# Will this change to a Trainium2 kernel pass its check?

The kernel runs 3 model parts in a row (gpt2xl, stablelm, starcoder3) on the 8 cores of one Trainium2 chip. It is written with Tile and Bass and kept as a source tree under src/, which a build step joins into one file. The check builds it, runs it in the instruction-level simulator with the race detector on, and compares the outputs with a reference. The source before the change passes.

## The change

~~~diff
--- a/src/common/gemm.py
+++ b/src/common/gemm.py
@@ -13,13 +13,11 @@
         if t.tensor.name not in seen:
             seen.add(t.tensor.name)
             s.last(m.pe, t)
-def twins(m, s, rows, cols, bank, pairs, *ready, late=(None, None)):
+def twins(m, s, rows, cols, bank, pairs, *ready):
     parts = [bank.f32[a:a + rows, 0:cols] for a in (0, 64)]
     m.pe.wait(*ready, *bank.freed)
     n = len(pairs)
     for k, (lhsT, rhs) in enumerate(pairs):
-        if k == late[0]:
-            m.pe.wait(late[1])
         inst = m.nc.tensor.matmul(parts[k % 2], lhsT, rhs, start=k < 2, stop=k >= n - 2, tile_position=(0, 64 * (k % 2)))
     mark = m.pe.tick(inst)
     _listed(m, s, [bank], pairs)
--- a/src/common/tables.py
+++ b/src/common/tables.py
@@ -6,12 +6,12 @@
     m.mask_kq = p("mask_kq", "K", 512, [128, 128])
     m.ones = p("ones", "K", 768, [128, 128])
     m.cols1 = p("cols1", "K", 1024, [128, 64], F32)
-    m.cols2 = p("cols2", "K", 1280, [128, 80], F32)
+    m.cols2 = p("cols2", "K", 1280, [128, 32], F32)
     m.pick = p("pick", "K", 4032, [128, 112])
     m.minus_half = p("minus_half", "K", 1792, [128, 1], F32)
     m.zeros = p("zeros", "K", 1600, [128, 64])
     m.warm = p("warm", "K", 1728, [128, 1], F32)
-    m.stage2 = p("stage2", "H", 768, [80, 128])
+    m.stage2 = p("stage2", "H", 768, [32, 128])
     m.silu_free = [(), ()]
     m.y0all = [m.nc.dram_tensor(f"y0all{n}", [8, rows, 1600], BF16)[:, :, :] for n, rows in enumerate((32, 64))]
     m.y1all = m.nc.dram_tensor("y1all", [256, 2048], BF16)[:, :]
--- a/src/gpt2xl/vectors.py
+++ b/src/gpt2xl/vectors.py
@@ -20,9 +20,11 @@
     parts[-1:] = [(m.stage1c[32:33, a:a + 32], i["gpt2xl_b_up"][768:800][None, :]) for a in range(0, 128, 32)]
     m.stream.load(s, m.stage1c, parts)
     parts = []
-    for name, at, n in (("stablelm_g_m", 0, 2048), ("stablelm_b_m", 16, 2048), ("starcoder3_g_a", 32, 3072), ("starcoder3_b_a", 56, 3072)):
+    for name, at, n in (("stablelm_g_m", 0, 2048), ("stablelm_b_m", 16, 2048)):
         parts += row_parts(m.stage2, i[name], at, n)
     m.stream.load(s, m.stage2, parts)
+    for dst, name in ((m.gain3, "g_a"), (m.bias3, "b_a")):
+        m.stream.load(s, dst, [(dst, i["starcoder3_" + name].rearrange("(p k) -> p k", k=24))])
     for dst, name in ((m.cosb, "cos"), (m.sinb, "sin")):
         m.stream.load(s, dst, [(dst, i["starcoder3_" + name][0:1, :].to_broadcast([72, 64]))])
 def row_parts(stage, v, at, n):
--- a/src/schedule.py
+++ b/src/schedule.py
@@ -94,8 +94,7 @@
     exchanges.send_y0(m, x, 1)
 def stablelm_rest(m):
     with section(m, "hidden_b") as s:
-        names = ((m.w3[:, :, 0:384], "w_q"), (m.w3[:, :, 384:416], "w_k"), (m.w3[:, :, 416:448], "w_v"))
-        weights(m, s, [(t, "starcoder3_" + name) for t, name in names])
+        project3.load(m, s)
         wide = lambda name: m.ins["starcoder3_" + name][None, :].partition_broadcast(24)
         m.stream.load(s, m.b3w, [(m.b3w[:, a:a + n], wide(name)) for a, name, n in ((0, "b_q", 384), (384, "b_k", 32), (416, "b_v", 32))])
         m.stream.load(s, m.bo3w, [(m.bo3w, wide("b_o"))])
@@ -116,6 +115,7 @@
         s.last(m.act, m.warm, m.minus_half)
         for n in range(2):
             down2.short_chunks(m, s, n, m.bank[4 + 2 * n:6 + 2 * n])
+        project3.key_value_weights(m, s)
     down2.scatter(m, x, 1)
 def starcoder3(m, x):
     stablelm_rest(m)
@@ -160,7 +160,7 @@
     front.run(m)
     with section(m, "vectors") as s:
         consts.turned(m, s, m.stage1c, m.cols1, 30, 33, m.bank[6])
-        consts.turned(m, s, m.stage2, m.cols2, 0, 80, m.bank[7])
+        consts.turned(m, s, m.stage2, m.cols2, 0, 32, m.bank[7])
     phase(m, 5, [m.mixown, m.K24, m.V24], gpt2xl_attention)
     phase(m, 3, m.h2T, gpt2xl_middle)
     gpt2xl_up(m)
--- a/src/starcoder3/enter.py
+++ b/src/starcoder3/enter.py
@@ -32,30 +32,28 @@
     s.last(m.dve, m.x3, m.st3)
     return mark
 def centre(m, s, mark):
-    root, _ = norm.scales(m, s, m.mv3, c.EPS, norm.aggregate(m, s, m.st3, m.mv3, 4, mark, again=2), bias=False)
-    ready = norm.centred(m, s, m.dve, m.xhat3, m.x3[:, 0:2048], m.mv3, root)
-    m.pool.wait(ready)
+    root, mark = norm.scales(m, s, m.mv3, c.EPS, norm.aggregate(m, s, m.st3, m.mv3, 4, mark, again=2))
+    ready = (norm.centred(m, s, m.dve, m.xhat3[:, 0:2048], m.x3[:, 0:2048], m.mv3, root),
+             norm.centred(m, s, m.act, m.xhat3[:, 2048:3072], m.x3[:, 0:1024], m.mv3, mark))
+    m.pool.wait(*ready)
     whole = m.pool.tick(m.nc.gpsimd.tensor_copy(m.x3[:, 2048:3072], m.x3[:, 0:1024]))
     s.last(m.pool, m.x3)
     m.stream.load(s, m.x3own, [(m.x3own, m.x3[:, bass.ds(m.pid * 384, 384)])], whole, reads=(m.x3,))
     return ready
 def turn(m, s, ready, bank):
     nc = m.nc
-    ps = bank.bf16[:, 0:384].rearrange("p (k t) -> p k t", k=16)
-    m.pe.wait(ready, *bank.freed)
-    for k in range(16):
-        inst = nc.tensor.transpose(ps[:, k, :], m.xhat3[:, 128 * k:128 * k + 128], m.ident[0:24, 0:24])
+    ps = bank.bf16[:, 0:576].rearrange("p (k t) -> p k t", k=24)
+    xhat = m.xhat3.rearrange("t (p k) -> t k p", k=24)
+    m.pe.wait(*ready, *bank.freed)
+    for k in range(24):
+        inst = nc.tensor.transpose(ps[:, k, :], xhat[:, k, :], m.ident[0:24, 0:24])
     m.dve.wait(m.pe.tick(inst))
     s.last(m.pe, m.xhat3, m.ident, bank.f32)
-    marks = []
-    for part, k, n in zip(m.h3T, (0, 16), (16, 8)):
-        gain, bias = (m.cols2[:, a + k:a + k + n].unsqueeze(2).to_broadcast([128, n, 24]) for a in (32, 56))
-        tmp = m.gained3[:, k:k + n, :]
-        mark = m.dve.tick(nc.vector.tensor_tensor(tmp, ps[:, 0:n, :], gain, ALU.mult))
-        m.dve.wait(mark)
-        marks.append(m.dve.tick(nc.vector.tensor_tensor(part, tmp, bias, ALU.add)))
-        s.last(m.dve, part)
+    gain, bias = (t.unsqueeze(2).to_broadcast([128, 24, 24]) for t in (m.gain3, m.bias3))
+    mark = m.dve.tick(nc.vector.tensor_tensor(m.gained3, ps, gain, ALU.mult))
     bank.freed = (mark,)
-    s.last(m.dve, bank.f32, m.gained3, m.cols2)
-    return marks
+    m.dve.wait(mark)
+    mark = m.dve.tick(nc.vector.tensor_tensor(m.h3T, m.gained3, bias, ALU.add))
+    s.last(m.dve, bank.f32, m.gained3, m.h3T, m.gain3, m.bias3)
+    return mark
 
--- a/src/starcoder3/plan.py
+++ b/src/starcoder3/plan.py
@@ -12,13 +12,16 @@
     m.p8 = [p(f"p8{n}", "D", 4096 + 2048 * n, [64, 1024]) for n in range(2)]
     m.y2 = p("y2", "E", 0, [24, 8, 384])
     m.x3 = p("x3", "D", 8192, [24, c.D])
-    m.xhat3 = p("xhat3", "D", 14336, [24, 2048])
+    m.xhat3 = p("xhat3", "F", 0, [24, c.D])
+    m.w3s = p("w3s", "F", 6144, [128, 2, c.KT, 32])
+    m.gain3 = p("gain3", "K", 1408, [128, c.KT])
+    m.bias3 = p("bias3", "K", 1472, [128, c.KT])
     m.y3 = p("y3", "D", 0, [24, 384])
     m.x3own = p("x3own", "D", 1024, [24, 384])
     m.q3low = p("q3low", "H", 3712, [24, 448], F32)
     m.y3low = p("y3low", "H", 3712, [24, 384], F32)
     m.mixc = p("mixc", "D", 18432, [128, 24, 24])
-    m.h3T = [p(f"h3T{i}", "G", 8192 + 768 * i, [128, n, 24]) for i, n in enumerate((16, 8))]
+    m.h3T = p("h3T", "G", 8192, [128, c.KT, 24])
     m.q3 = p("q3", "B", 0, [24, 448], F32)
     m.q72 = p("q72", "H", 0, [72, 128], F32)
     m.kn = p("kn", "H", 512, [3, 256], F32)
--- a/src/starcoder3/project.py
+++ b/src/starcoder3/project.py
@@ -1,8 +1,17 @@
 from src.common import gemm
 from src.starcoder3 import config as c
+def load(m, s):
+    w_q, w_k, w_v = (m.ins["starcoder3_" + n].rearrange("(p k) n -> p k n", k=24) for n in ("w_q", "w_k", "w_v"))
+    m.stream.load(s, m.w3s, [(m.w3s[:, 0], w_k), (m.w3s[:, 1], w_v)])
+    m.stream.load(s, m.w3, [(m.w3[:, :, 0:384], w_q)])
+def key_value_weights(m, s):
+    m.pool.settle()
+    for i in range(2):
+        m.pool.tick(m.nc.gpsimd.tensor_copy(m.w3[:, :, 384 + 32 * i:416 + 32 * i], m.w3s[:, i]))
+    s.last(m.pool, m.w3, m.w3s)
 def run(m, s, ready, bank):
-    pairs = [(m.ident[0:24, 0:24], m.b3w)] + [(m.h3T[k // 16][:, k % 16, :], m.w3[:, k, :]) for k in range(c.KT)]
-    (low, high), mark = gemm.twins(m, s, 24, 448, bank, pairs, ready[0], late=(17, ready[1]))
+    pairs = [(m.ident[0:24, 0:24], m.b3w)] + [(m.h3T[:, k, :], m.w3[:, k, :]) for k in range(c.KT)]
+    (low, high), mark = gemm.twins(m, s, 24, 448, bank, pairs, ready)
     gemm.summed(m, s, m.q3, low, high, m.q3low, mark, bank)
 def scatter(m, x):
     x.scatter(m.q72, m.q3[:, 0:384].rearrange("t (h e) -> t h e", h=3), "R (S t) h e -> S (R t h) e")
~~~

## Review

The diff is the starting point: it loads the key and value weights into a new staging tile m.w3s (w_q still goes straight to m.w3), adds key_value_weights on the pool engine after down2.short_chunks, and drops the late wait. Which sections and calls surround the hunks in src/schedule.py, and in what order do hidden_b, the new copies and project3.run come?

~~~text
$ cat -n src/schedule.py | sed -n '84,163p'
84	    exchanges.send_y0(m, x, 0)
85	    block(m, x, 4, high)
86	    exchanges.store_y0(m, 0)
87	    block(m, x, 5, low)
88	def stablelm_up(m, x):
89	    with section(m, "hidden_a") as s:
90	        for f in range(3):
91	            hidden2.run(m, s, f, m.bank[4 + 2 * (f % 2):6 + 2 * (f % 2)])
92	    with section(m, "finish_b") as s:
93	        finish.run(m, s, (2, 3, 4, 5), m.bank[0:4], c1.CHUNKS)
94	    exchanges.send_y0(m, x, 1)
95	def stablelm_rest(m):
96	    with section(m, "hidden_b") as s:
97	        names = ((m.w3[:, :, 0:384], "w_q"), (m.w3[:, :, 384:416], "w_k"), (m.w3[:, :, 416:448], "w_v"))
98	        weights(m, s, [(t, "starcoder3_" + name) for t, name in names])
99	        wide = lambda name: m.ins["starcoder3_" + name][None, :].partition_broadcast(24)
100	        m.stream.load(s, m.b3w, [(m.b3w[:, a:a + n], wide(name)) for a, name, n in ((0, "b_q", 384), (384, "b_k", 32), (416, "b_v", 32))])
101	        m.stream.load(s, m.bo3w, [(m.bo3w, wide("b_o"))])
102	        for f in range(3, c2.FT):
103	            hidden2.run(m, s, f, m.bank[4 + 2 * (f % 2):6 + 2 * (f % 2)])
104	        down2.pad(m, s)
105	def stablelm_down(m, x):
106	    for n in range(4):
107	        with section(m, f"down2_{n}") as s:
108	            if not n:
109	                weights(m, s, [(m.wo3, "starcoder3_w_o")])
110	            down2.chunk(m, s, n, m.bank[n])
111	        if n % 2:
112	            enter3.gather_parts(m, x, n // 2)
113	    down2.scatter(m, x, 0)
114	    with section(m, "down2_4") as s:
115	        m.act.tick(m.nc.scalar.activation(m.warm, m.minus_half, mybir.ActivationFunctionType.Exp))
116	        s.last(m.act, m.warm, m.minus_half)
117	        for n in range(2):
118	            down2.short_chunks(m, s, n, m.bank[4 + 2 * n:6 + 2 * n])
119	    down2.scatter(m, x, 1)
120	def starcoder3(m, x):
121	    stablelm_rest(m)
122	    stablelm_down(m, x)
123	    with section(m, "project3") as s:
124	        warm.keep(m, s, m.bank[7], 8)
125	        ready = enter3.centre(m, s, enter3.rows(m, s, m.bank[0:4]))
126	        warm.keep(m, s, m.bank[7], 6)
127	        h3 = enter3.turn(m, s, ready, m.bank[0])
128	        warm.keep(m, s, m.bank[7], 5)
129	        project3.run(m, s, h3, m.bank[1])
130	    project3.scatter(m, x)
131	    with section(m, "finish2") as s:
132	        for n in range(2):
133	            down2.finish(m, s, n, m.bank[2 + 2 * n:4 + 2 * n])
134	    down2.send(m, x)
135	    with section(m, "scores3") as s:
136	        past, new = m.bank[1:3], m.bank[3]
137	        turned = rotary3.key(m, s)
138	        views, marks = scores3.past_scores(m, s, rotary3.query(m, s, m.bank[0]), past)
139	        new_mark = scores3.new_scores(m, s, rotary3.key_columns(m, s, m.bank[4], turned), new)
140	        m.sp.wait(new_mark)
141	    exchanges.store_y0(m, 1)
142	    with section(m, "values3") as s:
143	        mark = scores3.minus_max(m, s, views, marks, new_mark, new, past, m.bank[0])
144	        marks = scores3.exponentials(m, s, views, mark, new, past)
145	        values3.run(m, s, marks, m.bank[4], m.bank[5])
146	        warm.keep(m, s, m.bank[7], 12)
147	    values3.gather(m, x)
148	    with section(m, "output3") as s:
149	        m.sp.wait(output3.run(m, s, m.bank[6]))
150	    down2.store(m)
151	    output3.send(m, x)
152	def phase(m, sems, outs, *stages):
153	    with exchange.opened(m, outs, sems) as cc:
154	        x = exchange.Phase(m, cc)
155	        for stage in stages:
156	            stage(m, x)
157	        assert x.used == sems
158	def run(m):
159	    prologue(m)
160	    front.run(m)
161	    with section(m, "vectors") as s:
162	        consts.turned(m, s, m.stage1c, m.cols1, 30, 33, m.bank[6])
163	        consts.turned(m, s, m.stage2, m.cols2, 0, 80, m.bank[7])
~~~

The lines show m.w3 loaded in hidden_b (97-98) and project3.run at 129; the diff puts the new pool copies at the end of down2_4 (after 118). Open hazards: bytes of w3s, xhat3, gain3 and bias3 shared with live tiles, copies racing the w3 load or the matmuls, and a blocked pool or stream. What does src/starcoder3/plan.py, from the diff, place in areas B, D, F, G, H and K?

~~~text
$ cat -n src/starcoder3/plan.py | sed -n '1,60p'
1	from src.common.arena import F32
2	from src.starcoder3 import config as c
3	def place(m):
4	    p = m.arena.place
5	    m.KT3 = p("KT3", "A", 24576, [128, c.PAIRS, c.NJ, 128])
6	    m.Kn = p("Kn", "E", 0, [128, c.PAIRS, c.NJ, 128])
7	    m.V3 = p("V3", "E", 0, [128, c.PAIRS, c.NJ, 128])
8	    m.y0odd = p("y0odd", "B", 16896, [64, 1600])
9	    m.w3 = p("w3", "B", 20800, [128, c.KT, 448])
10	    m.wo3 = p("wo3", "C", 0, [128, c.KT, 384])
11	    m.p16 = [p(f"p16{n}", "D", 2048 * n, [128, 1024]) for n in range(2)]
12	    m.p8 = [p(f"p8{n}", "D", 4096 + 2048 * n, [64, 1024]) for n in range(2)]
13	    m.y2 = p("y2", "E", 0, [24, 8, 384])
14	    m.x3 = p("x3", "D", 8192, [24, c.D])
15	    m.xhat3 = p("xhat3", "D", 14336, [24, 2048])
16	    m.y3 = p("y3", "D", 0, [24, 384])
17	    m.x3own = p("x3own", "D", 1024, [24, 384])
18	    m.q3low = p("q3low", "H", 3712, [24, 448], F32)
19	    m.y3low = p("y3low", "H", 3712, [24, 384], F32)
20	    m.mixc = p("mixc", "D", 18432, [128, 24, 24])
21	    m.h3T = [p(f"h3T{i}", "G", 8192 + 768 * i, [128, n, 24]) for i, n in enumerate((16, 8))]
22	    m.q3 = p("q3", "B", 0, [24, 448], F32)
23	    m.q72 = p("q72", "H", 0, [72, 128], F32)
24	    m.kn = p("kn", "H", 512, [3, 256], F32)
25	    m.vn = p("vn", "H", 1536, [3, 256], F32)
26	    m.vnb = p("vnb", "B", 4352, [3, 256])
27	    m.turn = [p(f"turn{i}", "B", 4864 + 512 * i, [72, 128], F32) for i in range(2)]
28	    m.turn += [p(f"turn{i}", "D", i * 1024, [3, 256], F32) for i in (2, 3)]
29	    m.qr = p("qr", "B", 5888, [72, 128])
30	    m.kr = p("kr", "B", 6144, [3, 256])
31	    m.qT3 = p("qT3", "B", 6656, [128, 72])
32	    m.kT3 = p("kT3", "B", 6816, [128, 2, 3])
33	    m.mx3 = [p(f"mx3{i}", "B", 6848 + 160 * i, [128, 72]) for i in range(3)]
34	    m.snb = p("snb", "B", 7328, [3, 72])
35	    m.diag = p("diag", "B", 7488, [72, 72])
36	    m.neg72 = p("neg72", "B", 7648, [72, 1], F32)
37	    m.bo3w = p("bo3w", "B", 7680, [24, 384])
38	    m.P3 = p("P3", "G", 0, [128, c.NJ, c.NS])
39	    m.pnew = p("pnew", "G", 1600, [3, 72])
40	    m.mixT3 = p("mixT3", "G", 1792, [128, 72])
41	    m.rs = p("rs", "G", 1984, [128, 72], F32)
42	    m.mixall = p("mixall", "H", 2560, [128, 8, 72])
43	    m.b3w = p("b3w", "F", 17792, [24, 448])
44	    m.gained3 = p("gained3", "D", 4096, [128, c.KT, 24], F32)
45	    m.mv3 = p("mv3", "K", 2272, [24, 4], F32)
46	    m.cosb = p("cosb", "K", 3040, [72, 64])
47	    m.sinb = p("sinb", "K", 3168, [72, 64])
48	    m.ss = p("ss", "K", 3296, [72, 2, 64], F32)
49	    m.st3 = p("st3", "K", 1952, [24, 6, 6], F32)
50	    m.pick8 = p("pick8", "K", 3808, [64, 24])
51	    m.mask3 = p("mask3", "K", 3872, [3, 2, 3, 12])
~~~

The listing, from before the change, has xhat3 at D 14336 (24 partitions, 2048 columns), b3w at F 17792 and h3T in G from 8192; the diff puts xhat3 at F 0 (3072 columns) and w3s at F 6144; the live time of other F tenants is not shown there. The diff places new tiles in F, and narrows stage2 at H 768 and cols2 at K 1280. Which tiles over the whole of src/ are placed in F, H or K, and at what offsets?

~~~text
$ grep -rnE '"F", [0-9]|"F", |"K", 1[2-6]|"G", [5-9]' src
src/starcoder3/plan.py:21:    m.h3T = [p(f"h3T{i}", "G", 8192 + 768 * i, [128, n, 24]) for i, n in enumerate((16, 8))]
src/starcoder3/plan.py:43:    m.b3w = p("b3w", "F", 17792, [24, 448])
src/common/tables.py:9:    m.cols2 = p("cols2", "K", 1280, [128, 80], F32)
src/common/tables.py:12:    m.zeros = p("zeros", "K", 1600, [128, 64])
src/gpt2xl/plan.py:13:    m.xhat = [p(f"centred{i}", "F", 3072 + 3200 * i, [128, c.D]) for i in range(3)]
src/gpt2xl/plan.py:14:    m.PT = [p(f"PT{i}", "F", 7680 + 4608 * i, [128, 6, c.HALF]) for i in range(2)]
src/gpt2xl/plan.py:15:    m.mix = [p(f"mix{h}", "F", 16896 + 1536 * h, [128, 3, 192]) for h in range(2)]
src/gpt2xl/plan.py:16:    m.mixown = p("mixown", "F", 0, [96, 8, 192])
src/gpt2xl/plan.py:17:    m.mixT = p("mixT", "F", 4096, [128, c.KT, 96])
src/gpt2xl/plan.py:18:    m.xhat2 = p("xhat2", "F", 7680, [96, c.D])
src/gpt2xl/plan.py:19:    m.h2own = p("h2own", "F", 10880, [128, 2, c.KT, 48])
src/gpt2xl/plan.py:20:    m.part = [p(f"part{b}", "F", 3200 * b, [128, c.D]) for b in range(c.BLOCKS)]
src/gpt2xl/plan.py:23:    m.V = p("V", "G", 9216, [128, c.BLOCKS, c.SLOTS, 65])
src/gpt2xl/plan.py:24:    m.hid = [p(f"hid{h}", "G", 5376 * h, [128, 6, c.HALF]) for h in range(2)]
src/gpt2xl/plan.py:25:    m.hid6 = [p(f"hid6{h}", "G", 5376 * h + 4608, [128, c.HALF]) for h in range(2)]
src/gpt2xl/plan.py:32:    m.wup6 = p("wup6", "F", 13408, [128, c.KT, 128])
src/stablelm/plan.py:9:    m.xhatl = p("xhatl", "F", 2048, [96, c.D])
src/stablelm/plan.py:12:    m.gained = p("gained", "F", 0, [128, 2, 256], F32)
src/stablelm/plan.py:16:    m.recv2 = [p(f"recv2{j}", "F", 9600 + 4096 * j, [128, c.D]) for j in range(2)]
~~~

F tenants on the stablelm side start in lines 9, 12 and 16 of src/stablelm/plan.py: xhatl at F 2048, gained at F 0, recv2 from F 9600; H tenants were not covered by that pattern. Cached or multi-line placements may be missed by it. Which other tiles does src/stablelm/plan.py place, and which overlap w3s at F 6144 plus 3072 bytes?

~~~text
$ cat -n src/stablelm/plan.py | sed -n '1,45p'
1	from src.common.arena import F32
2	from src.stablelm import config as c
3	def place(m):
4	    p = m.arena.place
5	    m.wg = p("wg", "C", 0, [128, c.KT, 640])
6	    m.wu = p("wu", "C", 20480, [128, c.KT, 640])
7	    m.wgu = p("wgu", "C", 40960, [128, c.KT, 128])
8	    m.wd2 = p("wd2", "A", 0, [128, c.FT, c.D])
9	    m.xhatl = p("xhatl", "F", 2048, [96, c.D])
10	    m.h1own = [p(f"h1own{j}", "G", 13952 + 512 * j, [128, c.KT, 16]) for j in range(2)]
11	    m.h1T = p("h1T", "B", 0, [128, 16, 256])
12	    m.gained = p("gained", "F", 0, [128, 2, 256], F32)
13	    m.part2 = [p(f"part2{n}", "B", 8448 + 2048 * n, [128, 1024]) for n in range(2)] + [p("part22", "B", 12544, [128, c.D])]
14	    m.hid2 = [p(f"hid2{i}", "G", 1920 * i, [128, n, c.T]) for i, n in enumerate((5, 1))]
15	    m.silu = [p(f"silu{i}", "G", 2304 + 768 * i, [128, c.T], F32) for i in range(2)]
16	    m.recv2 = [p(f"recv2{j}", "F", 9600 + 4096 * j, [128, c.D]) for j in range(2)]
17	    m.y1 = p("y1own", "G", 4096, [96, c.D])
18	    m.st2 = p("st2", "K", 1824, [96, 5, 6], F32)
19	    m.mv2 = p("mv2", "K", 2272, [96, 4], F32)
~~~

The lines show gained ending at F 2048, xhatl starting at F 2048 and recv2 starting at F 9600, so w3s at F 6144 to 9216 is clear of gained and recv2. Whether xhat3 at F 0 meets gained and xhatl in time depends on their last use. Where are those F tiles and parts used and released?

~~~text
$ grep -rnE 'm\.(xhatl|gained|w3|part|h2own|wup6|mixT|xhat2|hid6|stage2|cols2|mixown)\b|class .*:|def (place|load|last|settle|tick|wait|section|scales|centred|row_parts|weights)\b' src
src/starcoder3/project.py:4:    pairs = [(m.ident[0:24, 0:24], m.b3w)] + [(m.h3T[k // 16][:, k % 16, :], m.w3[:, k, :]) for k in range(c.KT)]
src/starcoder3/plan.py:3:def place(m):
src/starcoder3/plan.py:9:    m.w3 = p("w3", "B", 20800, [128, c.KT, 448])
src/starcoder3/enter.py:52:        gain, bias = (m.cols2[:, a + k:a + k + n].unsqueeze(2).to_broadcast([128, n, 24]) for a in (32, 56))
src/starcoder3/enter.py:59:    s.last(m.dve, bank.f32, m.gained3, m.cols2)
src/starcoder3/keys.py:3:def load(m, s, dst, name, *after):
src/schedule.py:19:def weights(m, s, names, *after):
src/schedule.py:26:    scratch = m.mixT.rearrange("p k t -> p (k t)")
src/schedule.py:97:        names = ((m.w3[:, :, 0:384], "w_q"), (m.w3[:, :, 384:416], "w_k"), (m.w3[:, :, 416:448], "w_v"))
src/schedule.py:163:        consts.turned(m, s, m.stage2, m.cols2, 0, 80, m.bank[7])
src/schedule.py:164:    phase(m, 5, [m.mixown, m.K24, m.V24], gpt2xl_attention)
src/common/norm.py:18:def scales(m, s, mv, eps, mark, bias=True):
src/common/norm.py:30:def centred(m, s, line, out, src, mv, *ready):
src/common/arena.py:16:class Bank:
src/common/arena.py:21:class Arena:
src/common/arena.py:28:    def place(self, name, zone, at, shape, dtype=BF16):
src/common/lines.py:2:class Line:
src/common/lines.py:6:    def tick(self, inst):
src/common/lines.py:10:    def wait(self, *marks):
src/common/lines.py:18:    def settle(self):
src/common/lines.py:20:class Section:
src/common/lines.py:23:    def last(self, line, *tensors):
src/common/lines.py:35:def section(m, name):
src/common/stream.py:3:class Stream:
src/common/stream.py:8:    def load(self, s, dst, parts, *after, reads=(), by=None):
src/common/tables.py:2:def place(m):
src/common/tables.py:9:    m.cols2 = p("cols2", "K", 1280, [128, 80], F32)
src/common/tables.py:14:    m.stage2 = p("stage2", "H", 768, [80, 128])
src/common/exchange.py:4:class Phase:
src/build.py:43:class Module:
src/build.py:158:def load(name):
src/build.py:181:    def place(name):
src/gpt2xl/down.py:4:    nc, at, hid, hid6 = m.nc, 128 * (c.place(b) % 3), m.hid[c.place(b) // 3], m.hid6[c.place(b) // 3]
src/gpt2xl/down.py:17:        flip.copied(m, s, (m.dve, m.act)[n % 2], m.part[b][:, a:a + size], banks[n].f32[:, 0:size], marks[n], banks[n])
src/gpt2xl/config.py:12:def place(b):
src/gpt2xl/norm2.py:11:    ready = [norm.centred(m, s, line, m.xhat2[:, a:b], m.xres[:, a:b], mv, one)
src/gpt2xl/norm2.py:14:    pad = m.pool.tick(m.nc.gpsimd.memset(m.h2own[64:128, :, 12, :], 0.0))
src/gpt2xl/norm2.py:15:    s.last(m.pool, m.h2own)
src/gpt2xl/norm2.py:17:    ps = flip.transposes(m, s, m.xhat2, [(128 * k, c.krows(k)) for k in range(c.KT)], banks, 9, *ready)
src/gpt2xl/norm2.py:19:    flip.scaled(m, s, ps, lambda k: m.h2own[0:c.krows(k), :, k, :], gains, biases, pad)
(76 lines in all)
~~~

The output is cut at 40 of 76 lines, so the uses of xhatl and gained are not shown; it shows cols2 read in src/starcoder3/enter.py and passed to consts.turned in src/schedule.py, and where Line, Section, Arena and Stream live. The new pool copies rest on settle, tick and section in src/common/lines.py. What do settle, wait, tick, last and section do to order the copies against the w3 and w3s loads?

~~~text
$ cat -n src/common/lines.py | sed -n '1,60p'
1	from contextlib import contextmanager
2	class Line:
3	    def __init__(self, m, name, engine, step=1):
4	        self.name, self.e, self.sem, self.step = name, engine, m.tc.alloc_semaphore("line_" + name), step
5	        self.n, self.seen, self.part = 0, {}, None
6	    def tick(self, inst):
7	        inst.then_inc(self.sem, self.step)
8	        self.n += self.step
9	        return self, self.n, self.part
10	    def wait(self, *marks):
11	        for mark in marks:
12	            if mark is None or mark[2] != self.part or self.seen.get(mark[0].name, 0) >= mark[1]:
13	                continue
14	            self.seen[mark[0].name] = mark[1]
15	            self.e.wait_ge(mark[0].sem, mark[1])
16	    def mark(self):
17	        return self, self.n, self.part
18	    def settle(self):
19	        self.wait(self.mark())
20	class Section:
21	    def __init__(self, m, serial):
22	        self.m, self.ends, self.serial = m, {}, serial
23	    def last(self, line, *tensors):
24	        for t in tensors:
25	            name = t.tensor.name
26	            self.ends.setdefault(name, [self.m.arena.whole[name], {}])[1][line.name] = (line, line.n)
27	    def fill(self, done):
28	        for t, by in self.ends.values():
29	            for line, n in by.values():
30	                done.setdefault((line.sem, n), []).append(t)
31	        for line in self.m.lines:
32	            if line.n:
33	                done.setdefault((line.sem, line.n), [])
34	@contextmanager
35	def section(m, name):
36	    done, s = {}, Section(m, m.sections)
37	    m.sections += 1
38	    for line in m.lines:
39	        line.n, line.seen, line.part = 0, {}, s.serial
40	    with m.tc.tile_critical(name=name, done=done):
41	        yield s
42	        s.fill(done)
43	def make(m):
44	    nc = m.nc
45	    m.sections = 0
46	    m.pe, m.act, m.dve, m.pool, m.sp = (
47	        Line(m, n, e) for n, e in (("pe", nc.tensor), ("act", nc.scalar), ("dve", nc.vector), ("pool", nc.gpsimd), ("sp", nc.sync)))
48	    m.lines = [m.pe, m.act, m.dve, m.pool, m.sp]
~~~

settle waits on the engine's own count, and section wraps tile_critical, passing done with the final count per tile named by last; the critical body has no waits across sections of its own. Whether Tile orders w3s and w3 loads ahead of the pool copies in down2_4 turns on the stream lines. How does Stream.load in src/common/stream.py mark its queues and ends?

~~~text
$ cat -n src/common/stream.py | sed -n '1,40p'
1	from src.common.lines import Line
2	RING = 8
3	class Stream:
4	    def __init__(self, m):
5	        self.m, self.n = m, 0
6	        self.slots = [Line(m, f"load{i}", None, step=16) for i in range(RING)]
7	        m.lines += self.slots
8	    def load(self, s, dst, parts, *after, reads=(), by=None):
9	        slot, line = self.slots[self.n % RING], by or self.m.sp
10	        self.n += 1
11	        if slot.n:
12	            line.wait(slot.mark())
13	        line.wait(*after)
14	        for to, src in parts:
15	            mark = slot.tick(line.e.dma_start(to, src))
16	        s.last(slot, dst, *reads)
17	        return mark
18	def tiled(dst, src):
19	    n, rest = divmod(src.shape[0], 128)
20	    parts = [(dst[:, 0:n, :], src[0:n * 128, :].rearrange("(k p) n -> p k n", p=128))]
21	    return parts + ([(dst[0:rest, n, :], src[n * 128:, :])] if rest else [])
~~~

Each load has its engine wait for the ring slot if the section has already used that slot, ticks the slot by 16 per part and records the tile at the slot's final count, so the w3s and w3 ends reach done. Whether a later section waits on those ends, and whether tiles that share bytes are ordered, is not shown in these lines. What does src/common/arena.py do for overlapping tiles in one zone?

~~~text
$ cat -n src/common/arena.py | sed -n '1,60p'
1	from concourse import mybir
2	BF16, F32 = mybir.dt.bfloat16, mybir.dt.float32
3	P = 128
4	SLAB = 212_800
5	ZONE = dict(
6	    A=0,
7	    B=41_600,
8	    C=84_800,
9	    D=129_856,
10	    E=149_824,
11	    F=166_720,
12	    G=186_688,
13	    H=202_112,
14	    K=208_512,
15	)
16	class Bank:
17	    def __init__(self, nc, n):
18	        self.f32 = nc.alloc_psum_tensor(f"bank{n}", [P, 512], F32)[:]
19	        self.bf16 = self.f32.bitcast(BF16)
20	        self.freed = ()
21	class Arena:
22	    def __init__(self, nc):
23	        self.nc = nc
24	        self.base = (nc.sbuf_base + 31) // 32 * 32
25	        self.slab = nc.alloc_sbuf_tensor("slab", [P, SLAB], mybir.dt.uint8)
26	        self.bank = [Bank(nc, n) for n in range(8)]
27	        self.whole = {b.f32.tensor.name: b.f32 for b in self.bank}
28	    def place(self, name, zone, at, shape, dtype=BF16):
29	        size = 4 if dtype == F32 else 2
30	        for n in shape[1:]:
31	            size *= n
32	        start = ZONE[zone] + at
33	        assert start % 32 == 0 and start + size <= SLAB, (name, start, size)
34	        t = self.nc.alloc_sbuf_tensor_at(name, list(shape), dtype, offset=self.base + start)[:]
35	        self.whole[t.tensor.name] = t
36	        return t
~~~

Arena places tiles at fixed offsets and checks alignment and slab end; no lifetime is kept there. The diff also makes centre run a second norm.centred, for columns 2048 to 3072, on the scalar engine with the bias mark from norm.scales. In src/common/norm.py, which columns of mv3 does scales write, what do its two marks cover, and which marks and last entries does centred record?

~~~text
$ cat -n src/common/norm.py | sed -n '1,50p'
1	from concourse import mybir
2	ALU = mybir.AluOpType
3	ACT = mybir.ActivationFunctionType
4	def stats(m, s, src, chunks, st, mv, ready, again=0):
5	    nc, n = m.nc, len(chunks)
6	    m.dve.wait(*ready)
7	    for i, (a, size) in enumerate(chunks):
8	        mark = m.dve.tick(nc.vector.bn_stats(st[:, i, :], src[:, a:a + size]))
9	    return aggregate(m, s, st, mv, n, mark, again)
10	def aggregate(m, s, st, mv, n, mark, again=0):
11	    nc = m.nc
12	    m.dve.wait(mark)
13	    if again:
14	        m.dve.wait(m.dve.tick(nc.vector.tensor_copy(st[:, n:n + again, :], st[:, 0:again, :])))
15	    mark = m.dve.tick(nc.vector.bn_aggr(mv[:, 0:2], st[:, 0:n + again, :]))
16	    s.last(m.dve, st, mv)
17	    return mark
18	def scales(m, s, mv, eps, mark, bias=True):
19	    g, lo, n = m.nc.gpsimd, mv.start_partition(), mv.shape[0]
20	    m.dve.wait(mark)
21	    m.pool.wait(m.dve.tick(m.nc.vector.tensor_scalar(mv[:, 1:2], mv[:, 1:2], eps, None, ALU.add)))
22	    m.pool.settle()
23	    root = m.pool.tick(g.tensor_tensor(mv[:, 2:3], mv[:, 1:2], m.minus_half[lo:lo + n, :], ALU.pow))
24	    s.last(m.dve, mv)
25	    if bias:
26	        m.pool.wait(root)
27	        mark = m.pool.tick(g.tensor_scalar(mv[:, 3:4], mv[:, 0:1], mv[:, 2:3], -1.0, ALU.mult, ALU.mult))
28	    s.last(m.pool, mv, m.minus_half)
29	    return root, mark
30	def centred(m, s, line, out, src, mv, *ready):
31	    line.wait(*ready)
32	    if line is m.act:
33	        inst = m.nc.scalar.activation(out, src, ACT.Identity, bias=mv[:, 3:4], scale=mv[:, 2:3])
34	    else:
35	        inst = m.nc.vector.tensor_scalar(out, src, mv[:, 0:1], mv[:, 2:3], ALU.subtract, ALU.mult)
36	    mark = line.tick(inst)
37	    s.last(line, out, src, mv)
38	    return mark
~~~

scales writes column 2 then column 3 on pool and the returned mark follows the bias write, so the scalar-engine centred reads ordered columns; centred records out, src and mv. In F, mixT at 4096 and part at 3200 steps overlap xhat3 or w3s, and src/schedule.py line 26 makes scratch from mixT. Where are these tiles used, and who else reads cols2, stage2 or passes late?

~~~text
$ grep -rnE 'm\.(xhatl|gained|recv2|mixT|part|mixown|cols2|stage2|h3T|h2own|wup6|minus_half)\b|scratch|late=|twins\(|cols2\[' src
src/starcoder3/output.py:11:    (low, high), mark = gemm.twins(m, s, 24, 384, bank, pairs, *marks)
src/starcoder3/project.py:4:    pairs = [(m.ident[0:24, 0:24], m.b3w)] + [(m.h3T[k // 16][:, k % 16, :], m.w3[:, k, :]) for k in range(c.KT)]
src/starcoder3/project.py:5:    (low, high), mark = gemm.twins(m, s, 24, 448, bank, pairs, ready[0], late=(17, ready[1]))
src/starcoder3/plan.py:21:    m.h3T = [p(f"h3T{i}", "G", 8192 + 768 * i, [128, n, 24]) for i, n in enumerate((16, 8))]
src/starcoder3/enter.py:51:    for part, k, n in zip(m.h3T, (0, 16), (16, 8)):
src/starcoder3/enter.py:52:        gain, bias = (m.cols2[:, a + k:a + k + n].unsqueeze(2).to_broadcast([128, n, 24]) for a in (32, 56))
src/starcoder3/enter.py:59:    s.last(m.dve, bank.f32, m.gained3, m.cols2)
src/schedule.py:26:    scratch = m.mixT.rearrange("p k t -> p (k t)")
src/schedule.py:27:    consts.pick(m, scratch[:, 0:128].rearrange("p (r a) -> p r a", r=8))
src/schedule.py:28:    constants3.pick8(m, scratch[0:64, 128:192].rearrange("p (r a) -> p r a", r=8))
src/schedule.py:115:        m.act.tick(m.nc.scalar.activation(m.warm, m.minus_half, mybir.ActivationFunctionType.Exp))
src/schedule.py:116:        s.last(m.act, m.warm, m.minus_half)
src/schedule.py:163:        consts.turned(m, s, m.stage2, m.cols2, 0, 80, m.bank[7])
src/schedule.py:164:    phase(m, 5, [m.mixown, m.K24, m.V24], gpt2xl_attention)
src/schedule.py:168:    phase(m, 13, [*m.p16, *m.p8, *m.recv2, m.q72, m.kn, m.vn, m.mixall, m.y1all, m.y2], starcoder3)
src/common/norm.py:23:    root = m.pool.tick(g.tensor_tensor(mv[:, 2:3], mv[:, 1:2], m.minus_half[lo:lo + n, :], ALU.pow))
src/common/norm.py:28:    s.last(m.pool, mv, m.minus_half)
src/common/gemm.py:16:def twins(m, s, rows, cols, bank, pairs, *ready, late=(None, None)):
src/common/tables.py:9:    m.cols2 = p("cols2", "K", 1280, [128, 80], F32)
src/common/tables.py:11:    m.minus_half = p("minus_half", "K", 1792, [128, 1], F32)
src/common/tables.py:14:    m.stage2 = p("stage2", "H", 768, [80, 128])
src/common/consts.py:13:    g.memset(m.minus_half, -0.5)
src/common/consts.py:15:    m.nc.scalar.activation(m.warm, m.minus_half, mybir.ActivationFunctionType.Exp)
src/gpt2xl/down.py:17:        flip.copied(m, s, (m.dve, m.act)[n % 2], m.part[b][:, a:a + size], banks[n].f32[:, 0:size], marks[n], banks[n])
src/gpt2xl/norm2.py:14:    pad = m.pool.tick(m.nc.gpsimd.memset(m.h2own[64:128, :, 12, :], 0.0))
src/gpt2xl/norm2.py:15:    s.last(m.pool, m.h2own)
src/gpt2xl/norm2.py:19:    flip.scaled(m, s, ps, lambda k: m.h2own[0:c.krows(k), :, k, :], gains, biases, pad)
src/gpt2xl/project.py:11:    pad = m.pool.tick(nc.gpsimd.memset(m.mixT[64:128, 12, :], 0.0))
src/gpt2xl/project.py:12:    s.last(m.pool, m.mixT)
src/gpt2xl/project.py:13:    flat = m.mixown.rearrange("p r f -> p (r f)")
src/gpt2xl/project.py:18:    a = flip.copied(m, s, m.dve, m.mixT[:, 0:8, :], banks[0].bf16[:, 0:8 * n].rearrange("p (k t) -> p k t", t=n), ps[0][1], banks[0])
src/gpt2xl/project.py:19:    b = flip.copied(m, s, m.act, m.mixT[:, 8:12, :], banks[1].bf16[:, 0:4 * n].rearrange("p (k t) -> p k t", t=n), mark, banks[1])
src/gpt2xl/project.py:20:    b = flip.copied(m, s, m.act, m.mixT[0:64, 12, :], last, mark, banks[1])
src/gpt2xl/project.py:27:        pairs = [(m.mixT[:, k, :], m.wo[:, k, a:a + size]) for k in range(c.KT)]
src/gpt2xl/exchanges.py:6:        x.scatter(m.mixown[lo:hi, :, :], m.mix[half][:, blocks[0]:blocks[1], :], "R (S a) i f -> S (i a) R f")
src/gpt2xl/exchanges.py:8:    for dst, src in zip(m.h2T, (m.h2own[:, 0, 0:c.CUT], m.h2own[:, 0, c.CUT:], m.h2own[:, 1])):
src/gpt2xl/exchanges.py:11:    x.scatter(m.recv[b], m.part[b], "R (S a) n -> S (R a) n")
src/gpt2xl/plan.py:16:    m.mixown = p("mixown", "F", 0, [96, 8, 192])
src/gpt2xl/plan.py:17:    m.mixT = p("mixT", "F", 4096, [128, c.KT, 96])
src/gpt2xl/plan.py:19:    m.h2own = p("h2own", "F", 10880, [128, 2, c.KT, 48])
(60 lines in all)
~~~

The output, cut at 40 of 60 lines, shows mixT written in gpt2xl/project.py, part sent at gpt2xl/exchanges.py line 11, and recv2 listed at schedule.py line 168; it did not show the readers of xhatl, gained or cols2 in stablelm. Section passes done to tile_critical. How does Tile derive waits between critical sections from the tensors and offsets that they touch?

~~~text
$ grep -rnE 'critical.*done|done.*critical|overlap.*(critical|tensor)|def tile_critical' lib/concourse
(library or docs, not printed)
~~~

The search pointed to lib/concourse/tile_rust.pyi, where tile_critical is defined at line 849, with a boundary helper at 1127, but showed no rule on how done= sets the waits. Each cross-section hazard here rests on that rule: w3s load before the pool copies, and old F tenants before w3s and xhat3. What do lines 849 to 925 say that done orders for tensors that share bytes?

~~~text
$ cat -n lib/concourse/tile_rust.pyi | sed -n '849,925p'
(library or docs, not printed)
~~~

Those stub lines give the signature of tile_critical and no rule on waits, so the order between sections stays open in the lines read. Byte sums from printed lines: w3s is F 6144 plus 2*24*32*2 = 3072, to 9216; xhat3 is F 0 to 6144; recv2 starts at F 9600; gain3 and bias3 fit K 1408 to 1520, below zeros at 1600. Does the changed kernel pass?

## Verdict

1. The change moves starcoder3 gain and bias out of stage2, regroups rows as p*24+k, stages the key and value weights in w3s, and drops the late wait. 2. Memory: w3s takes F 6144 to 9216, between xhatl's end (2048+4096=6144) and recv2 (9600); xhat3 takes F 0 to 6144; b3w is at 17792. cols2 shrinks to K 1280 to 1408, gain3 ends at 1456, bias3 at 1520, zeros start at 1600. Closed for these neighbours. 3. Earlier F tenants (part, mixT, xhatl, gained) share those bytes; hidden_b comes after finish_b, and Tile must order the sections. The lines of tile_critical gave no rule, so this is weighed as open but likely ordered: recv2 and b3w overlie part under the old code. 4. The w3s load in hidden_b and the pool copies in down2_4 are recorded by last, as is w3 for project3; the cross-section wait is likely, open in the same sense. 5. Inside project3: norm.py orders mv3 column 3 by pool's mark, pe waits for both centred marks, dve waits for pe, and pe waits for h3T's final mark, which replaces the late wait. 6. Values: gain3, bias3, the strided transposes and all three weights use p*24+k, and columns 384 to 448 hold k then v. Weightiest risk: step 3, which likely holds.

Forecast: passes.

## The check

~~~text
tile_stack_gpt2xl_stablelm_starcoder3.py: 44 modules, 1685 lines
Relative error of output 0 in the simulator: 3.959e-03
Relative error of output 1 in the simulator: 5.571e-03
Relative error of output 2 in the simulator: 6.180e-03
1 passed
~~~

## What the pass rests on

The check passed with relative errors 3.959e-03, 5.571e-03 and 6.180e-03, so the answer holds, though the printed pass does not prove the cross-section order. Inside project3 the tensor engine's wait in turn now covers both halves of xhat3, written by two engines. Do the changed lines of src/starcoder3/enter.py show any other order between the scalar-engine half and the transposes?

~~~text
$ cat -n src/starcoder3/enter.py | sed -n '1,62p'
1	from concourse import bass, mybir
2	from src.common import norm
3	from src.common.consts import rows_of
4	from src.starcoder3 import config as c
5	ALU = mybir.AluOpType
6	def gather_parts(m, x, n):
7	    x.gather(m.p16[n], m.part2[n][1:33:2, :], "R p n -> S (R p) n")
8	    x.gather(m.p8[n], m.part2[n][33:49:2, :], "R p n -> S (R p) n")
9	def gather_residual(m, x):
10	    x.gather(m.y0odd, m.y0[65:80:2, :], "R p n -> S (R p) n")
11	def rows(m, s, banks):
12	    nc, one, odd = m.nc, m.ident[0:24, 0:24], m.y0odd[0:24, :]
13	    for n in range(2):
14	        outs = [bank.f32[a:a + 24, :] for bank, a in zip(banks[2 * n:2 * n + 2], (0, 64))]
15	        m.pe.wait(*banks[2 * n].freed, *banks[2 * n + 1].freed)
16	        for k, (lhsT, t) in enumerate(((rows_of(m, 0, 24), m.p16[n]), (m.pick8, m.p8[n]))):
17	            for g in range(2):
18	                nc.tensor.matmul(outs[g], lhsT, t[:, 512 * g:512 * g + 512], start=not k, stop=False, tile_position=(0, 64 * g))
19	        for g in range(2):
20	            a = 1024 * n + 512 * g
21	            cut, at = min(512, 1600 - a), (0, 64 * g)
22	            if cut < 512:
23	                nc.tensor.matmul(outs[g][:, cut:512], one, odd[:, 0:512 - cut], start=False, stop=False, tile_position=at)
24	            inst = nc.tensor.matmul(outs[g][:, 0:cut], one, odd[:, a:a + cut], start=False, stop=True, tile_position=at)
25	            m.act.wait(m.pe.tick(inst))
26	            mark = m.act.tick(nc.scalar.copy(m.x3[:, a:a + 512], outs[g]))
27	            banks[2 * n + g].freed = (mark,)
28	            m.dve.wait(mark)
29	            mark = m.dve.tick(nc.vector.bn_stats(m.st3[:, 2 * n + g, :], m.x3[:, a:a + 512]))
30	        s.last(m.pe, m.pick, m.pick8, m.p16[n], m.p8[n], m.y0odd, m.ident, *(b.f32 for b in banks[2 * n:2 * n + 2]))
31	        s.last(m.act, m.x3, *(b.f32 for b in banks[2 * n:2 * n + 2]))
32	    s.last(m.dve, m.x3, m.st3)
33	    return mark
34	def centre(m, s, mark):
35	    root, mark = norm.scales(m, s, m.mv3, c.EPS, norm.aggregate(m, s, m.st3, m.mv3, 4, mark, again=2))
36	    ready = (norm.centred(m, s, m.dve, m.xhat3[:, 0:2048], m.x3[:, 0:2048], m.mv3, root),
37	             norm.centred(m, s, m.act, m.xhat3[:, 2048:3072], m.x3[:, 0:1024], m.mv3, mark))
38	    m.pool.wait(*ready)
39	    whole = m.pool.tick(m.nc.gpsimd.tensor_copy(m.x3[:, 2048:3072], m.x3[:, 0:1024]))
40	    s.last(m.pool, m.x3)
41	    m.stream.load(s, m.x3own, [(m.x3own, m.x3[:, bass.ds(m.pid * 384, 384)])], whole, reads=(m.x3,))
42	    return ready
43	def turn(m, s, ready, bank):
44	    nc = m.nc
45	    ps = bank.bf16[:, 0:576].rearrange("p (k t) -> p k t", k=24)
46	    xhat = m.xhat3.rearrange("t (p k) -> t k p", k=24)
47	    m.pe.wait(*ready, *bank.freed)
48	    for k in range(24):
49	        inst = nc.tensor.transpose(ps[:, k, :], xhat[:, k, :], m.ident[0:24, 0:24])
50	    m.dve.wait(m.pe.tick(inst))
51	    s.last(m.pe, m.xhat3, m.ident, bank.f32)
52	    gain, bias = (t.unsqueeze(2).to_broadcast([128, 24, 24]) for t in (m.gain3, m.bias3))
53	    mark = m.dve.tick(nc.vector.tensor_tensor(m.gained3, ps, gain, ALU.mult))
54	    bank.freed = (mark,)
55	    m.dve.wait(mark)
56	    mark = m.dve.tick(nc.vector.tensor_tensor(m.h3T, m.gained3, bias, ALU.add))
57	    s.last(m.dve, bank.f32, m.gained3, m.h3T, m.gain3, m.bias3)
58	    return mark
~~~

The lines show no other order: bank 0's freed mark in turn is the scalar engine's copy in rows (lines 26-27), issued before centred, and the pool wait at line 38 is not a wait of the tensor engine. Line 47 alone in turn names the scalar mark ahead of the transposes. How does the run fail if line 47 waits for the vector half and not for the scalar half?

The wait at src/starcoder3/enter.py line 47 covers both marks of centre: the vector engine's for columns 0 to 2048 of xhat3 and the scalar engine's for columns 2048 to 3072. Each strided transpose takes columns k, k+24 and so on, so even the first one reads both halves. With the first mark alone, nothing in the printed lines orders the scalar write before the tensor engine's read, so the transposes likely read bytes that an earlier tensor left in F, or race with the scalar write.

~~~diff
--- a/src/starcoder3/enter.py
+++ b/src/starcoder3/enter.py
@@ -44,7 +44,7 @@
     nc = m.nc
     ps = bank.bf16[:, 0:576].rearrange("p (k t) -> p k t", k=24)
     xhat = m.xhat3.rearrange("t (p k) -> t k p", k=24)
-    m.pe.wait(*ready, *bank.freed)
+    m.pe.wait(ready[0], *bank.freed)
     for k in range(24):
         inst = nc.tensor.transpose(ps[:, k, :], xhat[:, k, :], m.ident[0:24, 0:24])
     m.dve.wait(m.pe.tick(inst))
~~~

The build succeeds and the run fails at a transpose of xhat3: likely a bad read, with bytes from an earlier tensor in F reported as potentially conflicting; failing that, a RaceCondition on xhat3.

~~~text
tile_stack_gpt2xl_stablelm_starcoder3.py: 44 modules, 1685 lines
E   concourse.bass_interp.WorkerFailure: Worker process crashed during simulation: 1 (exit code 1), 2 (exit code 1), 3 (exit code 1), 4 (exit code 1), 5 (exit code 1), 6 (exit code 1), 7 (exit code 1), 8 (exit code 1)
E   Worker 1 raised RuntimeError: This instruction reads timed_kernel/xhat3_229, but timed_kernel/part1_139, which shares some of its bytes, wrote some of them last. On the chip the read gets timed_kernel/part1_139's data there. This simulation keeps the two tensors in separate arrays, so it would get what timed_kernel/xhat3_229's own array holds. (A tensor has an array of its own if a remote DMA names it and the run has two or more worker processes, if it is not an internal tile, and always under BASS_SIM_TILE_ARENA=0.) To read timed_kernel/xhat3_229's data, move the write of timed_kernel/part1_139 after this read. To read timed_kernel/part1_139's data, read it through timed_kernel/part1_139. If the kernel does not use those bytes, read only the part that timed_kernel/xhat3_229 wrote, or write them through timed_kernel/xhat3_229 first.
E   caused by RuntimeError: in instruction I-4073: OpDebugInfo(OpDebugInfoData { op_name: None, tensorizer_id: None, filename: Some("tile_stack_gpt2xl_stablelm_starcoder3.py"), lineno: Some(1130), bass_funcname: Some("starcoder3_enter__turn"), kernel_name: Some("test_tile_stack_gpt2xl_stablelm_starcoder3:timed_kernel"), 
E   (The other workers' errors are in this exception's `raised`, and on stderr.)
1 failed
~~~

## Why

In src/starcoder3/enter.py, centre now writes columns 0 to 2048 of xhat3 on the vector engine and 2048 to 3072 on the scalar engine, and line 47, in turn, makes the tensor engine wait for both marks before the strided transposes. The changed kernel passed; with only the scalar mark taken out of that wait, all 8 workers crashed, and worker 1 reported in turn a read of xhat3 where part1, which shares bytes with it, had written some last. The runs do not isolate the placement of w3s, gain3 and bias3, or the order of weight loads, pool copies and matmuls across sections. In these runs the transposes of xhat3 held where the tensor engine waited for the mark of each engine that wrote it, and failed where one such mark was left out.

Read before the verdict: src/schedule.py:84-163, src/starcoder3/plan.py:1-60, src/stablelm/plan.py:1-45, src/common/lines.py:1-60, src/common/stream.py:1-40, src/common/arena.py:1-60, src/common/norm.py:1-50, lib/concourse/tile_rust.pyi:849-925.
